# Will this change to a Trainium2 kernel pass its check?

The kernel runs 3 model parts in a row (pythia410, gru, glmedge) on the 8 cores of one Trainium2 chip. It is written with Tile and Bass and kept as a source tree under src/, which a build step joins into one file. The check builds it, runs it in the instruction-level simulator with the race detector on, and compares the outputs with a reference. The source before the change passes.

## The change

~~~diff
--- a/src/common/exchange.py
+++ b/src/common/exchange.py
@@ -1,18 +1,18 @@
 from contextlib import contextmanager
-from src.common import costs
+from src.common import costs, order
 from src.common.types import GROUPS, SIZE
 from src.common.weave import Do
 from src.tuning import CAUTION
 class Exchange:
     def __init__(self, kit):
-        self.kit, self.cc, self.slots, self.sent = kit, None, {}, {}
+        self.kit, self.cc, self.slots, self.sent, self.readers = kit, None, {}, {}, {}
     @contextmanager
     def opened(self, rows):
         outs = list({str(id(tile.tensor)) + str(tile.offset): tile for _, tile in rows}.values())
         with self.kit.tc.collective(replica_groups=GROUPS, shared_outs=outs, sems=len(rows)) as cc:
             self.cc, self.slots = cc, {key: (t, s) for (key, t), s in zip(rows, cc.sems)}
             yield
-    def _send(self, key, src, after, until, caution, pattern):
+    def _send(self, key, src, after, until, caution, pattern, behind=()):
         tile, sem = self.slots[key]
         size = SIZE[tile.dtype]
         for n in tile.shape:
@@ -20,6 +20,8 @@
         yield Do({"POOL": costs.SEND}, after=after, until=until)
         self.cc.remote_dma_broadcast_einops(tile, src, remote_sem=sem, **pattern)
         self.sent[key] = self.cc.last_trigger
+        for one in behind:
+            order.after(self.kit, self.sent[key], one, reason="refill")
         self.cc.wait_inc(sem, 16, acquire=[tile])
         self.kit.post(key, costs.arrival(size) + caution)
     def observe(self, key):
@@ -33,8 +35,10 @@
     def read(self, key, *instructions):
         for one in instructions:
             self.kit.tc.declare_no_dep(one.ins, self.sent[key].ins, reason="the arrivals count the own send")
-    def scatter(self, key, src, after=None, until=(), caution=CAUTION):
-        return self._send(key, src, after, until, caution, dict(rearrange="R (S i) f -> S (R i) f"))
+    def read_last(self, key, instruction):
+        self.readers.setdefault(key, []).append(instruction)
+    def scatter(self, key, src, after=None, until=(), caution=CAUTION, behind=()):
+        return self._send(key, src, after, until, caution, dict(rearrange="R (S i) f -> S (R i) f"), behind)
     def gather(self, key, src, after=None, until=(), caution=CAUTION):
         pieces = src.rearrange_multi_partition("(c i) f -> c i f", c=8)
         return self._send(key, pieces, after, until, caution, dict(repeat="R c i f -> S (R i) (c f)"))
--- a/src/common/stream.py
+++ b/src/common/stream.py
@@ -12,7 +12,7 @@
     def queue(self, name):
         return {"SP": self.kit.nc.sync, "ACT": self.kit.nc.scalar}[name]
     def store(self, out, src):
-        self.kit.nc.sync.dma_start(out=out, in_=src)
+        return self.kit.nc.sync.dma_start(out=out, in_=src)
     def load(self, pairs, queue="SP", piece=PIECE):
         sem = self.ring[self.turn % RING]
         self.turn += 1
--- a/src/glmedge/loads.py
+++ b/src/glmedge/loads.py
@@ -5,7 +5,6 @@
 from src.glmedge import config as c
 from src.glmedge import plan
 from src.pythia410 import config as p
-from src.pythia410.output import BUFFERS
 def pieces(kit):
     ins = kit.ins
     w = lambda n: ins["glmedge_" + n][:, :]
@@ -39,9 +38,6 @@
     kit.spawn(kit.consts.row_sum("e_fold", c.SLOTS, 1.0, [(st.sums, 0)]), rank)
     kit.spawn(order(kit, st), rank)
     kit.spawn(matrices(kit, st, sin), rank)
-    for b in range(8):
-        seen = [("p_sent", b + BUFFERS)] if b + BUFFERS < 10 else []
-        kit.spawn(more_slots(kit, [("e_on_rows", b)], (("p_out", b), ("gx", b), *seen)), rank)
     last = p.BLOCKS - 1
     for name, key in (("e_on_x", "normal"), ("e_on_up", "hidden"), ("e_on_qkv", "projected")):
         kit.spawn(more_slots(kit, [(name, i) for i in range(plan.ROWS[name][1])], ((key, last),)), rank)
--- a/src/glmedge/output.py
+++ b/src/glmedge/output.py
@@ -34,6 +34,8 @@
     kit.copy(last.engine, own[:], acc[:])
     kit.give(*piece.slots)
     yield from kit.exchange.collect("e_final", own[:])
-    yield Do({"SP": costs.ISSUE}, until=("e_final",))
-    kit.stream.store(kit.outs[2][:, :].rearrange("t (b f) -> b t f", b=2), kit.exchange.slots["e_final"][0])
+    yield Do({"SP": 2 * costs.ISSUE}, until=("e_final",))
+    for b in range(2):
+        out = kit.outs[2][:, b * 2 * c.PIECE : (b + 1) * 2 * c.PIECE]
+        kit.stream.store(out, kit.exchange.slots["e_final"][0][b * c.SEQS : (b + 1) * c.SEQS, :])
 
--- a/src/glmedge/plan.py
+++ b/src/glmedge/plan.py
@@ -28,12 +28,11 @@
     "e_mix_t": (256, 1),
     "e_split": (1024, 1),
     "e_final": (2048, 1),
-    "e_piece": (2048, 9),
-    "e_on_rows": (2048, 8, "p_gather", 0),
+    "e_piece": (2048, 16),
     "e_on_x": (2048, 2, "p_x", 0),
     "e_on_up": (2048, 4, "p_up", 0),
     "e_on_qkv": (2048, 3, "p_qkv", 0),
 }
 RINGS = {"e_kt": 3, "e_piece": ROWS["e_piece"][1]}
-SLOTS = [(name, i) for name in ("e_piece", "e_on_rows", "e_on_x", "e_on_up", "e_on_qkv") for i in range(ROWS[name][1])]
+SLOTS = [(name, i) for name in ("e_piece", "e_on_x", "e_on_up", "e_on_qkv") for i in range(ROWS[name][1])]
 
--- a/src/gru/cell.py
+++ b/src/gru/cell.py
@@ -12,6 +12,7 @@
     for j in range(c.TILES):
         one = nc.tensor.matmul(ps[:, j, :], lhsT=rows[:, j * P : (j + 1) * P], rhs=st.odd[:], start=True, stop=True)
         kit.exchange.read(key, one)
+    kit.exchange.read_last(key, one)
     last = yield Do(costs.evac(512), take=("g_x_t",))
     x_t = kit.new("g_x_t", [P, c.TILES, c.ROWS], BF16, last.slots[0])
     kit.copy(last.engine, x_t[:], ps[:])
--- a/src/memory.py
+++ b/src/memory.py
@@ -22,14 +22,16 @@
     "c_flipped": (256, 1),
     "c_mean": (512, 1),
 }
-SCATTERS = p_plan.ROWS["p_scatter"][1]
+BUFFERS = p_plan.ROWS["p_scatter"][1]
+assert p_plan.ROWS["p_gather"][1] == BUFFERS
 ROWS = {**COMMON, **p_plan.ROWS, **g_plan.ROWS, **e_plan.ROWS}
 RINGS = {**p_plan.RINGS, **g_plan.RINGS, **e_plan.RINGS}
 def swapped(kit):
     wide = lambda name, slot: kit.new(name, [P, p.WIDTH], BF16, slot)[:]
-    parts = [wide("p_scatter", i) for i in range(SCATTERS)]
-    rows = [(("p_scatter", b), parts[b % SCATTERS]) for b in range(p.BLOCKS)]
-    rows += [(("p_gather", b), wide("p_gather", b)) for b in range(p.BLOCKS)]
+    rows = []
+    for name in ("p_scatter", "p_gather"):
+        tiles = [wide(name, i) for i in range(BUFFERS)]
+        rows += [((name, b), tiles[b % BUFFERS]) for b in range(p.BLOCKS)]
     states = [kit.new("g_state", [P, g.TILES, g.PAIR, g.ROWS], BF16, i) for i in range(2)]
     rows += [(("g_state", i), states[i // 2 % 2][:, :, i % 2, :]) for i in range(g.STEPS)]
     twice = {n: [wide(n, i) for i in range(2)] for n in ("g_rows", "g_scatter")}
--- a/src/pythia410/output.py
+++ b/src/pythia410/output.py
@@ -16,9 +16,11 @@
     send, slot = yield from rows_out(kit, "p_send", terms, 5, (("mix", b), ("hid", b), "w_down"))
     kit.give(st.mix_t.pop(b)[1], st.hid.pop(b)[1])
     kit.post(("parts", b))
+    before = []
     if b >= BUFFERS:
         yield from kit.exchange.observe(("p_gather", b - BUFFERS))
-    yield from kit.exchange.scatter(("p_scatter", b), send[:], until=(("parts", b),), caution=caution(b))
+        before = kit.exchange.readers.pop(("p_gather", b - BUFFERS))
+    yield from kit.exchange.scatter(("p_scatter", b), send[:], until=(("parts", b),), caution=caution(b), behind=before)
     kit.give(slot)
     kit.post(("p_sent", b))
 def own_rows(kit, st, b):
@@ -44,7 +46,7 @@
     yield from kit.exchange.gather(key, own[:], caution=caution(b))
     kit.give(last.slots[0])
     yield Do({"SP": costs.ISSUE}, until=(key,))
-    kit.stream.store(kit.outs[0][b * P : (b + 1) * P, :], kit.exchange.slots[key][0])
+    kit.exchange.read_last(key, kit.stream.store(kit.outs[0][b * P : (b + 1) * P, :], kit.exchange.slots[key][0]))
     kit.post(("p_out", b))
     kit.post(("stored", b), costs.LATENCY)
 
--- a/src/pythia410/plan.py
+++ b/src/pythia410/plan.py
@@ -37,7 +37,7 @@
     "p_own_xb": (512, 2),
     "p_own": (256, 3),
     "p_scatter": (2048, 3),
-    "p_gather": (2048, 10),
+    "p_gather": (2048, 3),
 }
 RINGS = {name: ROWS[name][1] for name in ("p_x", "p_hat", "p_hat_t", "p_exp", "p_q", "p_mix_t", "p_gelu", "p_hid", "p_send", "p_own_x", "p_own_xb", "p_own")}
 
~~~

## Review

The diff adds the parameter behind and the table readers to Exchange, and shrinks p_gather from 10 buffers to 3. First the whole of src/common/exchange.py, named in the diff: what do observe, read, collect and _send wait on?

~~~text
$ cat -n src/common/exchange.py | sed -n '1,60p'
1	from contextlib import contextmanager
2	from src.common import costs
3	from src.common.types import GROUPS, SIZE
4	from src.common.weave import Do
5	from src.tuning import CAUTION
6	class Exchange:
7	    def __init__(self, kit):
8	        self.kit, self.cc, self.slots, self.sent = kit, None, {}, {}
9	    @contextmanager
10	    def opened(self, rows):
11	        outs = list({str(id(tile.tensor)) + str(tile.offset): tile for _, tile in rows}.values())
12	        with self.kit.tc.collective(replica_groups=GROUPS, shared_outs=outs, sems=len(rows)) as cc:
13	            self.cc, self.slots = cc, {key: (t, s) for (key, t), s in zip(rows, cc.sems)}
14	            yield
15	    def _send(self, key, src, after, until, caution, pattern):
16	        tile, sem = self.slots[key]
17	        size = SIZE[tile.dtype]
18	        for n in tile.shape:
19	            size *= n
20	        yield Do({"POOL": costs.SEND}, after=after, until=until)
21	        self.cc.remote_dma_broadcast_einops(tile, src, remote_sem=sem, **pattern)
22	        self.sent[key] = self.cc.last_trigger
23	        self.cc.wait_inc(sem, 16, acquire=[tile])
24	        self.kit.post(key, costs.arrival(size) + caution)
25	    def observe(self, key):
26	        yield Do({"POOL": 0.05}, until=(key,))
27	        pool = self.kit.nc.gpsimd
28	        pool.keepalive_nop([pool.lower_ap(self.slots[key][0])])
29	    def settle(self, until, keys):
30	        yield Do({"SP": 2.5}, until=until)
31	        sync, rows = self.kit.nc.sync, [self.slots[key][0] for key in keys]
32	        sync.keepalive_nop([sync.lower_ap(row) for row in rows])
33	    def read(self, key, *instructions):
34	        for one in instructions:
35	            self.kit.tc.declare_no_dep(one.ins, self.sent[key].ins, reason="the arrivals count the own send")
36	    def scatter(self, key, src, after=None, until=(), caution=CAUTION):
37	        return self._send(key, src, after, until, caution, dict(rearrange="R (S i) f -> S (R i) f"))
38	    def gather(self, key, src, after=None, until=(), caution=CAUTION):
39	        pieces = src.rearrange_multi_partition("(c i) f -> c i f", c=8)
40	        return self._send(key, pieces, after, until, caution, dict(repeat="R c i f -> S (R i) (c f)"))
41	    def slices(self, key, src, after=None, until=(), caution=CAUTION):
42	        return self._send(key, src, after, until, caution, dict(repeat="R t f -> S t R f"))
43	    def deal(self, key, src, after=None, until=(), caution=CAUTION):
44	        pieces = src.rearrange_multi_partition("(n x) f -> n x f", n=4)
45	        return self._send(key, pieces, after, until, caution, dict(rearrange="R n (S i) f -> S (R n i) f"))
46	    def collect(self, key, src, after=None, until=(), caution=CAUTION):
47	        pieces = src.rearrange_multi_partition("(n y) f -> n y f", n=2)
48	        return self._send(key, pieces, after, until, caution, dict(repeat="R n y f -> S (y R) (n f)"))
~~~

Exchange.observe at lines 25-28 puts a keepalive_nop on gpsimd that takes the tile as operand; _send records cc.last_trigger at line 22 and the wait_inc at 23. The diff passes behind from src/pythia410/output.py. In that file, which observe stands before each send?

~~~text
$ cat -n src/pythia410/output.py | sed -n '1,60p'
1	from src.common import costs
2	from src.common.project import rows_out
3	from src.common.types import ALU, BF16, F32, P
4	from src.common.sums import add_parts
5	from src.common.weave import Do, Moment
6	from src.pythia410 import config as c
7	from src.pythia410 import plan
8	from src.tuning import CAUTION, HASTE
9	BUFFERS = plan.ROWS["p_scatter"][1]
10	def caution(b):
11	    return HASTE if b in (0, 6, 7) else CAUTION
12	def parts(kit, st, b):
13	    def terms():
14	        mix_t, hid = st.mix_t[b][0], st.hid[b][0]
15	        return [(mix_t[:], st.out[:, 0, :], [mix_t, st.out])] + [(hid[:, i, :], st.down[:, i, :], [hid, st.down]) for i in range(c.HIDDEN_TILES)]
16	    send, slot = yield from rows_out(kit, "p_send", terms, 5, (("mix", b), ("hid", b), "w_down"))
17	    kit.give(st.mix_t.pop(b)[1], st.hid.pop(b)[1])
18	    kit.post(("parts", b))
19	    if b >= BUFFERS:
20	        yield from kit.exchange.observe(("p_gather", b - BUFFERS))
21	    yield from kit.exchange.scatter(("p_scatter", b), send[:], until=(("parts", b),), caution=caution(b))
22	    kit.give(slot)
23	    kit.post(("p_sent", b))
24	def own_rows(kit, st, b):
25	    piece = yield Do({"SP": costs.ISSUE}, until=("pid",), take=("p_own_x",))
26	    x = kit.new("p_own_x", [P, P], BF16, piece.slots[0])
27	    kit.stream.load([(x, x[:], kit.ins["pythia410_x"][kit.own(b * P, c.OWN), :].rearrange("i (c f) -> c i f", f=P))])
28	    last = yield Do({"POOL": costs.pool(P)}, after=Moment(piece.end + costs.LATENCY), until=("p_bias_sum",), take=("p_own_xb",))
29	    out = kit.new("p_own_xb", [P, P], F32, last.slots[0])
30	    kit.nc.gpsimd.tensor_tensor(out[:], x[:], st.bias_sum[:], ALU.add)
31	    kit.give(*piece.slots)
32	    st.xb[b] = out, last.slots[0]
33	    kit.post(("xb", b))
34	def finish(kit, st, b):
35	    nc, key = kit.nc, ("p_gather", b)
36	    piece = yield Do({"PE": costs.pe(P, 8)}, until=(("p_scatter", b), ("xb", b), "c_halves"), take=("bank",))
37	    acc = kit.bank(piece.slots[0], [P, P], F32)
38	    add_parts(kit, acc, ("p_scatter", b), kit.sum_rows)
39	    last = yield Do({"DVE": costs.dve(P)}, take=("p_own",))
40	    own = kit.new("p_own", [P, P], BF16, last.slots[0])
41	    xb, slot = st.xb.pop(b)
42	    nc.vector.tensor_tensor(own[:], acc[:], xb[:], ALU.add)
43	    kit.give(piece.slots[0], slot)
44	    yield from kit.exchange.gather(key, own[:], caution=caution(b))
45	    kit.give(last.slots[0])
46	    yield Do({"SP": costs.ISSUE}, until=(key,))
47	    kit.stream.store(kit.outs[0][b * P : (b + 1) * P, :], kit.exchange.slots[key][0])
48	    kit.post(("p_out", b))
49	    kit.post(("stored", b), costs.LATENCY)
~~~

observe at src/pythia410/output.py:20 waits until the p_gather key is posted, and the store at 46-47 waits until the same key. The diff also touches src/gru/cell.py. Which keys do its matmuls read, and after which posts?

~~~text
$ cat -n src/gru/cell.py | sed -n '1,50p'
1	from src.common import costs
2	from src.common.types import ACT, ALU, BF16, F32, P
3	from src.common.weave import Do
4	from src.gru import config as c
5	from src.tuning import HASTE
6	def drive(kit, st, i):
7	    nc, key = kit.nc, ("p_gather", i)
8	    u, s = divmod(i, c.PAIR)
9	    piece = yield Do({"PE": costs.pe(c.ROWS, 8)}, until=(key, "g_first"), take=("bank",))
10	    ps = kit.bank(piece.slots[0], [P, c.TILES, c.ROWS], F32)
11	    rows = kit.exchange.slots[key][0]
12	    for j in range(c.TILES):
13	        one = nc.tensor.matmul(ps[:, j, :], lhsT=rows[:, j * P : (j + 1) * P], rhs=st.odd[:], start=True, stop=True)
14	        kit.exchange.read(key, one)
15	    last = yield Do(costs.evac(512), take=("g_x_t",))
16	    x_t = kit.new("g_x_t", [P, c.TILES, c.ROWS], BF16, last.slots[0])
17	    kit.copy(last.engine, x_t[:], ps[:])
18	    kit.give(piece.slots[0])
19	    kit.post(("gx", i))
20	    before = (("drive", i - 1),) if s else ()
21	    piece = yield Do({"PE": costs.pe(c.ROWS, 27)}, until=(("g_in", 2), "g_bias", *before), take=() if s else ("hold",))
22	    if s == 0:
23	        st.units[u] = kit.bank(7, [P, 4, c.PAIR, c.ROWS], F32), piece.slots[0]
24	    acc = st.units[u][0]
25	    for gate in range(3):
26	        out = acc[:, gate, s, :]
27	        for j in range(c.TILES):
28	            first = s + gate + j == 0
29	            nc.tensor.matmul(out, lhsT=st.w_in[:, gate, j, :], rhs=x_t[:, j, :], start=first, stop=False, skip_group_check=True)
30	        bias = st.bias[:, gate * P : (gate + 1) * P]
31	        nc.tensor.matmul(out, lhsT=bias, rhs=kit.consts.first[:, 0 : c.ROWS], start=False, stop=False, skip_group_check=True)
32	    kit.give(*last.slots)
33	    kit.post(("drive", i))
34	def step(kit, st, i):
35	    nc = kit.nc
36	    u, s = divmod(i, c.PAIR)
37	    yield Do({"PE": costs.pe(c.ROWS, 24)}, until=(("drive", i), ("g_state", i - 1), ("g_back", 2)))
38	    acc, hold = st.units[u]
39	    state = kit.exchange.slots["g_state", i - 1][0] if i else st.first
40	    for gate in range(3):
41	        for j in range(c.TILES):
42	            last = j == c.TILES - 1
43	            one = nc.tensor.matmul(acc[:, 1 + gate, s, :], lhsT=st.w_back[:, gate, j, :], rhs=state[:, j, :], start=False, stop=last, skip_group_check=True)
44	            if i:
45	                kit.exchange.read(("g_state", i - 1), one)
46	    kit.post(("step", i))
47	    yield Do({"ACT": costs.act(P)})
48	    rz = kit.new("g_gates", [P, 2, c.ROWS], F32)
49	    nc.scalar.activation(rz[:], acc[:, 1:3, s, :], ACT.Tanh, scale=0.5)
50	    reset, inner, fresh, kept, minus, kept_half = (kit.new("g_small", [P, c.ROWS], F32)[:] for _ in range(6))
~~~

Not yet shown is what else names p_gather, or the order helper that the new send uses. A grep of src for p_gather, exchange.read, the order function and the keys around them: who else reads or places p_gather, and where is order.after defined?

~~~text
$ grep -rnE 'p_gather|p_scatter|e_on_rows|gather_x|def after|import.*order|BUFFERS|SCATTERS|exchange\.read|"p_out"|"gx"|"p_sent"|"stored"' src
src/gru/tail.py:11:    piece = yield Do({"SP": costs.ISSUE_OWN}, until=(("stored", 2 * u), ("stored", 2 * u + 1)), take=("g_res",))
src/gru/tail.py:24:            kit.exchange.read(("g_state", c.PAIR * u + s), one)
src/gru/tail.py:36:    kit.exchange.read(("g_mixed", u), one)
src/gru/cell.py:7:    nc, key = kit.nc, ("p_gather", i)
src/gru/cell.py:14:        kit.exchange.read(key, one)
src/gru/cell.py:19:    kit.post(("gx", i))
src/gru/cell.py:45:                kit.exchange.read(("g_state", i - 1), one)
src/schedule.py:81:        keys = [("p_scatter", b) for b in range(p.BLOCKS - 1)] + [("g_state", i) for i in range(g.STEPS)]
src/schedule.py:83:        kit.spawn(kit.exchange.settle((*keys, ("p_out", p.BLOCKS - 2)), keys), 99)
src/common/sums.py:7:        kit.exchange.read(key, one)
src/common/stream.py:1:from src.common import costs, order
src/common/order.py:2:def after(kit, later, earlier, reason="pace"):
src/memory.py:25:SCATTERS = p_plan.ROWS["p_scatter"][1]
src/memory.py:30:    parts = [wide("p_scatter", i) for i in range(SCATTERS)]
src/memory.py:31:    rows = [(("p_scatter", b), parts[b % SCATTERS]) for b in range(p.BLOCKS)]
src/memory.py:32:    rows += [(("p_gather", b), wide("p_gather", b)) for b in range(p.BLOCKS)]
src/pythia410/output.py:9:BUFFERS = plan.ROWS["p_scatter"][1]
src/pythia410/output.py:19:    if b >= BUFFERS:
src/pythia410/output.py:20:        yield from kit.exchange.observe(("p_gather", b - BUFFERS))
src/pythia410/output.py:21:    yield from kit.exchange.scatter(("p_scatter", b), send[:], until=(("parts", b),), caution=caution(b))
src/pythia410/output.py:23:    kit.post(("p_sent", b))
src/pythia410/output.py:35:    nc, key = kit.nc, ("p_gather", b)
src/pythia410/output.py:36:    piece = yield Do({"PE": costs.pe(P, 8)}, until=(("p_scatter", b), ("xb", b), "c_halves"), take=("bank",))
src/pythia410/output.py:38:    add_parts(kit, acc, ("p_scatter", b), kit.sum_rows)
src/pythia410/output.py:48:    kit.post(("p_out", b))
src/pythia410/output.py:49:    kit.post(("stored", b), costs.LATENCY)
src/pythia410/plan.py:4:    "p_out": (2048, 1),
src/pythia410/plan.py:39:    "p_scatter": (2048, 3),
src/pythia410/plan.py:40:    "p_gather": (2048, 10),
src/pythia410/loads.py:38:    st.out = kit.new("p_out", [P, 1, c.WIDTH], BF16)
src/glmedge/plan.py:32:    "e_on_rows": (2048, 8, "p_gather", 0),
src/glmedge/plan.py:38:SLOTS = [(name, i) for name in ("e_piece", "e_on_rows", "e_on_x", "e_on_up", "e_on_qkv") for i in range(ROWS[name][1])]
src/glmedge/loads.py:8:from src.pythia410.output import BUFFERS
src/glmedge/loads.py:43:        seen = [("p_sent", b + BUFFERS)] if b + BUFFERS < 10 else []
src/glmedge/loads.py:44:        kit.spawn(more_slots(kit, [("e_on_rows", b)], (("p_out", b), ("gx", b), *seen)), rank)
~~~

That grep placed order.after at src/common/order.py:2 and a spawn in src/schedule.py; the earlier read of src/gru/cell.py has drive, at lines 7-9, waiting for a p_gather key as observe does. In src/schedule.py, pointed to by its line 81, in which order and rank are drive, finish and parts spawned?

~~~text
$ cat -n src/schedule.py | sed -n '1,80p'
1	from src import memory
2	from src.common.kit import Kit
3	from src.common.report import report
4	from src.common.types import BF16, F32, P
5	from src.common.weave import Do
6	from src.glmedge import attend as e_attend
7	from src.glmedge import config as e
8	from src.glmedge import loads as e_loads
9	from src.glmedge import output as e_output
10	from src.glmedge import query
11	from src.gru import cell, tail
12	from src.gru import config as g
13	from src.gru import loads as g_loads
14	from src.pythia410 import attend, hidden, loads, output, project
15	from src.pythia410 import config as p
16	from src import tuning as t
17	REPORT = True
18	def pythia410(kit):
19	    st = loads.start(kit, 0)
20	    for b in range(p.BLOCKS):
21	        rank = t.BLOCK * b
22	        kit.spawn(project.normalize(kit, st, b), rank + t.NORMALIZE)
23	        kit.spawn(project.qkv(kit, st, b), rank + t.QKV)
24	        kit.spawn(hidden.hidden(kit, st, b), rank + t.HIDDEN)
25	        kit.spawn(attend.attend(kit, st, b, rank + t.ATTEND), rank + t.ATTEND)
26	        kit.spawn(output.parts(kit, st, b), rank + t.PARTS)
27	        kit.spawn(output.own_rows(kit, st, b), rank + t.OWN)
28	        kit.spawn(output.finish(kit, st, b), t.STEP if b < g.STEPS else rank + t.FINISH)
29	def warm_up(kit):
30	    piece = yield Do({"PE": 4.0}, until=("c_ones",), take=("bank",))
31	    acc = kit.bank(piece.slots[0], [P, P], F32)
32	    for i in range(60):
33	        kit.nc.tensor.matmul(acc[:], lhsT=kit.consts.ones[:], rhs=kit.consts.ones[:], start=True, stop=True)
34	    yield Do({"ACT": 0.3})
35	    junk = kit.new("p_mix", [P, P], BF16)
36	    kit.nc.scalar.copy(junk[:], acc[:])
37	    kit.give(*piece.slots)
38	def gru(kit):
39	    st = g_loads.start(kit, 1.0)
40	    st.states = kit.states
41	    for i in range(g.STEPS):
42	        kit.spawn(cell.drive(kit, st, i), t.STEP)
43	        kit.spawn(cell.step(kit, st, i), t.STEP)
44	    for u in range(g.UNITS):
45	        rank = t.UNITS[u]
46	        kit.spawn(tail.residual(kit, st, u), rank)
47	        kit.spawn(tail.mixed(kit, st, u), rank)
48	        kit.spawn(tail.mlp(kit, st, u), rank)
49	def glmedge(kit):
50	    st = e_loads.start(kit, t.GLM_LOADS)
51	    st.kt = {}
52	    kit.spawn(query.blank(kit, st), t.GLM)
53	    for n in range(e.HALF // 4):
54	        kit.spawn(e_attend.flip_keys(kit, st, n), t.GLM)
55	    x = lambda: kit.exchange.slots["g_final", 0][0][0 : e.SEQS, :]
56	    def front():
57	        yield from query.normalize(kit, st, x, (("g_final", 0), "e_matrices", "e_pick", "e_blank"))
58	        yield from query.project(kit, st)
59	        heads = yield from query.turn(kit, st)
60	        yield from query.place(kit, st, heads)
61	        weight = yield from e_attend.weights(kit, st)
62	        yield from e_attend.mix(kit, st, weight)
63	        yield from e_output.parts(kit, st, x)
64	        yield from e_output.finish(kit, st)
65	    kit.spawn(front(), t.GLM)
66	def run(tc, ins, outs):
67	    kit = Kit(tc, ins, outs, memory.ROWS, memory.RINGS)
68	    kit.sum_rows = [kit.new("c_sum", [P, 32], BF16) for _ in range(2)]
69	    kit.sum_rows_whole = [kit.new("c_whole", [P, 32], BF16) for _ in range(2)]
70	    kit.mean_of_pieces, sixteen = kit.new("c_mean", [P, P], F32), kit.new("c_sixteen", [P, 16], BF16)
71	    with kit.exchange.opened(memory.swapped(kit)), tc.manual_schedule():
72	        kit.spawn(kit.consts.stage(), -20.0)
73	        kit.spawn(kit.consts.row_sum("c_halves", p.OWN, 0.5, [(kit.sum_rows[0], 0), (kit.sum_rows[1], 16)]), 4)
74	        kit.spawn(kit.consts.row_sum("c_wholes", g.OWN, 1.0, [(kit.sum_rows_whole[0], 0), (kit.sum_rows_whole[1], 16), (sixteen, 0)]), 14)
75	        kit.spawn(kit.consts.piece_mean(kit.mean_of_pieces, sixteen), 15)
76	        kit.spawn(kit.find_core(), 0.15)
77	        kit.spawn(warm_up(kit), 0.0)
78	        pythia410(kit)
79	        gru(kit)
80	        glmedge(kit)
~~~

The grep placed order.after at src/common/order.py:2 and the diff calls it with the send trigger as later and the reader as earlier. In src/common/order.py, does the helper create a synchronising dependency or a mere scheduling order?

~~~text
$ cat -n src/common/order.py | sed -n '1,30p'
1	from concourse import mybir
2	def after(kit, later, earlier, reason="pace"):
3	    info = mybir.DependencyInfo(mybir.DependencyClass.Sync, mybir.DependencyReason.DATA)
4	    kit.tc.add_manual_dep(later.ins, earlier.ins.name, info, reason=reason)
~~~

The emission order needs the weave rule and the ranks. A grep of src for the class and methods of the weave and for the tuning constants PARTS, STEP, BLOCK, FINISH, HASTE and CAUTION: where is the next step chosen, and with which ranks?

~~~text
$ grep -rnE 'def (spawn|post|give|run|step|weave|pick|ready|more_slots)|class (Do|Moment|Weave)|^(PARTS|STEP|BLOCK|FINISH|HASTE|CAUTION|GLM|GLM_LOADS|UNITS|OWN|HIDDEN|ATTEND|QKV|NORMALIZE)\b|g_first|^GROUPS|^ *(BLOCKS|STEPS|SEQS|PIECE|SLOTS) *=|e_final' src
src/gru/config.py:1:STEPS = 8
src/gru/config.py:7:UNITS = STEPS // PAIR
src/gru/config.py:8:OWN = 16
src/gru/cell.py:9:    piece = yield Do({"PE": costs.pe(c.ROWS, 8)}, until=(key, "g_first"), take=("bank",))
src/gru/cell.py:34:def step(kit, st, i):
src/gru/loads.py:58:        kit.post("g_first")
src/schedule.py:66:def run(tc, ins, outs):
src/common/section.py:14:    def run(self, steps):
src/common/stream.py:6:PIECE = 1024
src/common/weave.py:4:class Moment(float):
src/common/weave.py:10:class Do:
src/common/weave.py:36:class Weave:
src/common/weave.py:40:    def spawn(self, stage, rank, after=START):
src/common/weave.py:43:    def post(self, key, delay=0.0):
src/common/weave.py:45:    def give(self, *slots):
src/common/weave.py:79:    def run(self):
src/common/types.py:9:GROUPS = [list(range(CORES))]
src/memory.py:41:    return rows + [("e_split", kit.new("e_split", [P, e.PIECE], BF16)[:]), ("e_final", kit.new("e_final", [2 * e.SEQS, 2 * e.PIECE], BF16)[:])]
src/pythia410/config.py:2:BLOCKS = 10
src/pythia410/config.py:9:OWN = 16
src/tuning.py:2:BLOCK = 10.0
src/tuning.py:3:NORMALIZE, QKV, HIDDEN, ATTEND, PARTS, OWN, FINISH = -15.0, 6.0, 3.0, -2.0, 18.0, 10.0, 13.0
src/tuning.py:4:CAUTION, HASTE = 2.0, 0.2
src/tuning.py:5:STEP = -5.0
src/tuning.py:6:UNITS = (25.0, -4.0, 85.0, -4.0)
src/tuning.py:7:GLM_LOADS, GLM = 52.0, 92.0
src/glmedge/config.py:1:SEQS = 48
src/glmedge/config.py:11:PIECE = 512
src/glmedge/config.py:16:PARTS = 4
src/glmedge/config.py:17:SLOTS = 32
src/glmedge/output.py:36:    yield from kit.exchange.collect("e_final", own[:])
src/glmedge/output.py:37:    yield Do({"SP": costs.ISSUE}, until=("e_final",))
src/glmedge/output.py:38:    kit.stream.store(kit.outs[2][:, :].rearrange("t (b f) -> b t f", b=2), kit.exchange.slots["e_final"][0])
src/glmedge/plan.py:30:    "e_final": (2048, 1),
src/glmedge/plan.py:38:SLOTS = [(name, i) for name in ("e_piece", "e_on_rows", "e_on_x", "e_on_up", "e_on_qkv") for i in range(ROWS[name][1])]
src/glmedge/loads.py:49:def more_slots(kit, slots, until):
src/glmedge/loads.py:77:def pickers(kit, st, rank):
~~~

src/tuning.py gives STEP -5.0, BLOCK 10.0 and PARTS 18.0, so drive outranks or underranks parts by a rule in the weave; e_final is 96 by 1024 (src/memory.py:41), and two row halves match the two column halves of 1024 in the diff. In src/common/weave.py, what gives a step's earliest start?

~~~text
$ cat -n src/common/weave.py | sed -n '1,80p'
1	from src.common.costs import handoff
2	from src.tuning import SLACK
3	LATE = 1e9
4	class Moment(float):
5	    def __new__(cls, time, engine=None, origin=None):
6	        self = super().__new__(cls, time)
7	        self.engine, self.origin = engine, origin
8	        return self
9	START = Moment(0.0)
10	class Do:
11	    def __init__(self, costs, after=None, until=(), take=(), behind=None):
12	        self.costs, self.after, self.until, self.take, self.behind = costs, after, until, take, behind
13	class Piece:
14	    def __init__(self, engine, end, slots, behind):
15	        self.engine, self.end, self.slots, self.behind = engine, end, slots, behind
16	class Slot:
17	    def __init__(self, ring, index):
18	        self.ring, self.index, self.time = ring, index, START
19	class Shared:
20	    def __init__(self, kit, tile, slot, readers):
21	        self.kit, self.tile, self.slot, self.readers = kit, tile, slot, readers
22	    def done(self):
23	        self.readers -= 1
24	        if not self.readers:
25	            self.kit.give(self.slot)
26	class Countdown:
27	    def __init__(self, kit, key, left):
28	        self.kit, self.key, self.left = kit, key, left
29	    def one_done(self):
30	        self.left -= 1
31	        if not self.left:
32	            self.kit.post(self.key)
33	class Task:
34	    def __init__(self, stage, rank, after):
35	        self.stage, self.rank, self.last, self.do = stage, rank, after, None
36	class Weave:
37	    def __init__(self, rings):
38	        self.rings = {name: [Slot(name, i) for i in range(n)] for name, n in rings.items()}
39	        self.free, self.posted, self.tasks, self.now, self.log = {}, {}, [], START, []
40	    def spawn(self, stage, rank, after=START):
41	        self.tasks.append(Task(stage, rank, after))
42	        self._advance(self.tasks[-1], None)
43	    def post(self, key, delay=0.0):
44	        self.posted[key] = Moment(self.now + delay, origin=self.now.origin) if delay else self.now
45	    def give(self, *slots):
46	        for slot in slots:
47	            slot.time = self.now
48	            self.rings[slot.ring].append(slot)
49	    def _advance(self, task, value):
50	        try:
51	            task.do = task.stage.send(value)
52	        except StopIteration:
53	            self.tasks.remove(task)
54	    def _needs(self, task):
55	        do = task.do
56	        if any(key not in self.posted for key in do.until):
57	            return None
58	        needs = {str(key): self.posted[key] for key in do.until} | {"after": task.last if do.after is None else do.after}
59	        for ring in set(do.take):
60	            slots, count = sorted((s.time for s in self.rings[ring]), key=float), do.take.count(ring)
61	            if len(slots) < count:
62	                return None
63	            needs["slot of " + ring] = slots[count - 1]
64	        return needs
65	    def _start(self, task):
66	        do, needs, starts = task.do, self._needs(task), []
67	        if needs is None:
68	            return LATE, "", 0.0
69	        for engine, us in do.costs.items():
70	            start = max([self.free.get(engine, START)] + [m + handoff(getattr(m, "engine", None), engine) for m in needs.values()])
71	            starts.append((start + us, start, engine, us))
72	        _, start, engine, us = min(starts)
73	        return start, engine, us
74	    def busy(self):
75	        total = {}
76	        for engine, start, end, *_ in self.log:
77	            total[engine] = total.get(engine, 0.0) + end - start
78	        return total
79	    def run(self):
80	        while self.tasks:
~~~

The previous grep placed the g_first post at src/gru/loads.py:58, which drive awaits together with the p_gather key. In that file, what does the post of g_first wait on?

~~~text
$ cat -n src/gru/loads.py | sed -n '20,90p'
20	    weights = [(("g_in", i), one) for i, one in enumerate(load)] + [(("g_back", i), one) for i, one in enumerate(more)]
21	    kit.spawn(stream.flow(weights, until=("pid", "up", ("up", "bias"))), rank)
22	    h0, own = kit.new("g_h0", [c.ROWS, c.WIDTH], BF16), kit.new("g_h0_own", [c.ROWS, P], BF16)
23	    stream.add(rank + 0.1, "g_h0", lambda: (h0, h0[:], w("h0")), lambda: (own, own[:], w("h0")[:, kit.own(0, P)]), until=("pid",))
24	    first_state(kit, st, h0, own, rank)
25	    st.w_o = kit.new("g_out", [P, c.TILES, P], BF16)
26	    load = [lambda: (st.w_o, st.w_o[:], w("w_o").rearrange("(j p) n -> p j n", p=P))]
27	    more = [lambda: (st.bias_o, st.bias_o[0:1, :], v("b_o").unsqueeze(0))]
28	    (gain, one), (shift, two) = (stream.column("g_gains", v(n), c.TILES) for n in ("g_m", "b_m"))
29	    raw, three = stream.row("g_raw", [v("b_mup")], c.HIDDEN_TILES * P)
30	    st.bias_down = kit.new("g_bias_down", [P, P], BF16)
31	    pieces = v("b_mdown").rearrange("(c f) -> c f", f=P)[:, None, :].to_broadcast([8, c.OWN, P])
32	    last = lambda: (st.bias_down, st.bias_down[:], pieces)
33	    stream.add(rank + 12, "g_small", *more, *one, *two, *three, last, until=("g_zero",))
34	    st.up = kit.new("g_up", [P, c.TILES, c.HIDDEN_TILES * P], BF16)
35	    up, ups = (lambda t: lambda j: t[:, j, :])(st.up), w("w_mup").rearrange("(p j) n -> p j n", j=c.TILES)
36	    st.down, downs = stream.deep("g_down", w("w_mdown"), c.HIDDEN_TILES, c.WIDTH)
37	    weights = [("g_out", load[0])] + [(("g_up_raw", j), lambda j=j: (st.up, st.up[:, j : j + 4, :], ups[:, j : j + 4, :])) for j in (0, 4)]
38	    kit.spawn(stream.flow(weights + [(("g_down", i), one) for i, one in enumerate(downs)]), rank + 12)
39	    st.bias_up = kit.new("g_bias_up", [P, c.HIDDEN_TILES * P], BF16)
40	    raws = (("g_up_raw", 0), ("g_up_raw", 4), "g_small")
41	    kit.spawn(fold.bias(kit, "g_up", st.bias_up, up, shift, raw[:], raws), rank + 12)
42	    kit.spawn(fold.scale(kit, "g_up", up, up, gain, (("g_up", "bias"),)), rank + 12)
43	    return st
44	def first_state(kit, st, h0, own, rank):
45	    nc, ident = kit.nc, kit.consts.identity
46	    st.half = kit.new("g_half", [P, c.ROWS], F32)
47	    st.odd = kit.new("g_odd", [P, c.ROWS], BF16)
48	    def zero():
49	        yield Do({"POOL": 1.0})
50	        nc.gpsimd.memset(st.bias[:], 0.0)
51	        st.bias_o = kit.new("g_bias_o", [P, P], BF16)
52	        nc.gpsimd.memset(st.bias_o[:], 0.0)
53	        kit.post("g_zero")
54	    def turn():
55	        yield Do({"POOL": 0.3}, until=("c_ones",))
56	        ones = kit.consts.ones[:, 0 : c.ROWS]
57	        nc.gpsimd.affine_select(st.odd[:], ones, [[-2, c.ROWS]], ALU.is_equal, 0.0, base=-1, channel_multiplier=1)
58	        kit.post("g_first")
59	        piece = yield Do({"PE": costs.pe(c.ROWS, 9)}, until=("g_h0", "c_identity"), take=("bank", "bank"))
60	        ps, mine = (kit.bank(slot, [P, n, c.ROWS], BF16) for slot, n in zip(piece.slots, (c.TILES, 1)))
61	        for j in range(c.TILES):
62	            nc.tensor.transpose(ps[:, j, :], h0[:, j * P : (j + 1) * P], ident[0 : c.ROWS, 0 : c.ROWS])
63	        nc.tensor.transpose(mine[:, 0, :], own[:], ident[0 : c.ROWS, 0 : c.ROWS])
64	        yield Do({"DVE": costs.dve16(512) + 0.2})
65	        st.first = kit.new("g_h0_t", [P, c.TILES, c.ROWS], BF16)
66	        nc.vector.tensor_copy(st.first[:], ps[:])
67	        nc.vector.tensor_scalar(st.half[:], mine[:, 0, :], 0.5, None, ALU.mult)
68	        kit.give(*piece.slots)
69	        kit.post(("g_state", -1))
70	    kit.spawn(zero(), rank)
71	    kit.spawn(turn(), rank)
~~~

g_first needs just c_ones (src/gru/loads.py:55-58), so the first step of drive awaits the p_gather key, a bank and PE; _start at src/common/weave.py:65-73 gives its earliest start. The method run begins at line 79. Does rank or start time decide emission between drive, store and observe, once the key is posted?

~~~text
$ cat -n src/common/weave.py | sed -n '79,125p'
79	    def run(self):
80	        while self.tasks:
81	            starts = [(*self._start(task), i) for i, task in enumerate(self.tasks)]
82	            first = min(starts)[0]
83	            if first >= LATE:
84	                waits = [(t.rank, t.do.costs, [k for k in t.do.until if k not in self.posted], t.do.take) for t in self.tasks]
85	                raise RuntimeError(f"nothing can go on: {waits}")
86	            _, start, i, engine, us = min((self.tasks[i].rank, s, i, e, us) for s, e, us, i in starts if s <= first + SLACK)
87	            task, taken = self.tasks[i], []
88	            waits = self._needs(task) | {"engine": self.free.get(engine, START)}
89	            why = max(waits, key=lambda k: waits[k] + (0 if k == "engine" else handoff(getattr(waits[k], "engine", None), engine)))
90	            cause = why, getattr(waits[why], "origin", None)
91	            for ring in task.do.take:
92	                slot = min(self.rings[ring], key=lambda s: (s.time, s.index))
93	                self.rings[ring].remove(slot)
94	                taken.append(slot)
95	            self.now = self.free[engine] = Moment(start + us, engine, len(self.log))
96	            self.log.append((engine, start, self.now, task.rank, task.stage.__name__, *cause))
97	            own, other = self.now, None
98	            if task.do.behind:
99	                begins = [(max(self.free.get(e, START), start + late), us, e) for e, (late, us) in task.do.behind.items()]
100	                begin, us, other = min(begins, key=lambda x: x[0] + x[1])
101	                self.now = self.free[other] = Moment(begin + us, other, len(self.log))
102	                self.log.append((other, begin, self.now, task.rank, task.stage.__name__, "behind", len(self.log) - 1))
103	            task.last = self.now
104	            self._advance(task, Piece(engine, own, taken, other))
105	        return self.now
~~~

The run method at src/common/weave.py:81-86 takes the lowest rank among starts within SLACK, so drive and store (rank -5) precede an observe unless PE, SP or a bank is late. The orders hang on cc.last_trigger from src/common/exchange.py:22. A grep of lib: does one broadcast make one trigger?

~~~text
$ grep -rnE 'last_trigger|def add_manual_dep|def remote_dma_broadcast_einops|def _?trigger|trigger_dma|def wait_inc|def declare_no_dep|def keepalive_nop' lib/concourse
(library or docs, not printed)
~~~

Nothing so far has shown the durations of an arrival, a send and a PE piece behind the emission order of src/common/weave.py:81-86, nor the slot numbering of src/glmedge/loads.py in the diff. A grep of src for the cost definitions, SLACK, bank counts, p ring sizes and more_slots: how long are an arrival, a send and a PE piece?

~~~text
$ grep -rnE '^(SEND|ISSUE|ISSUE_OWN|LATENCY|SLACK)|def (arrival|pe|pool|handoff|evac|dve|act|more_slots)\b|^    return .*(size|us|/ )|"bank":|"hold":|"p_(send|hid|mix_t|own|exp|x|hat)":|SLOTS|e_piece|last_trigger|order\.after' src
src/common/costs.py:1:def handoff(source, target):
src/common/costs.py:5:def pe(columns, times=1):
src/common/costs.py:6:    return times * max(0.038, columns / 1830 + 0.001)
src/common/costs.py:9:def act(n):
src/common/costs.py:11:def dve(n):
src/common/costs.py:14:    return 0.14 + n * 0.00107 / mode
src/common/costs.py:15:def pool(n):
src/common/costs.py:18:SEND = 0.08
src/common/costs.py:19:ISSUE, LATENCY, RATE = 0.47, 2.2, 230_000.0
src/common/costs.py:21:ISSUE_OWN = 0.8
src/common/costs.py:22:def arrival(bytes_per_core):
src/common/costs.py:23:    return 3.4 + bytes_per_core / 105_000.0
src/common/costs.py:24:def evac(n, bits=32):
src/common/kit.py:14:        self.weave = Weave({"bank": SHARED, **rings})
src/common/stream.py:40:                order.after(self.kit, dma, self.issued[-DEPTH])
src/common/exchange.py:22:        self.sent[key] = self.cc.last_trigger
src/pythia410/plan.py:11:    "p_x": (2048, 2),
src/pythia410/plan.py:12:    "p_hat": (2048, 1),
src/pythia410/plan.py:25:    "p_exp": (5120, 2),
src/pythia410/plan.py:30:    "p_mix_t": (256, 3),
src/pythia410/plan.py:32:    "p_hid": (1024, 2),
src/pythia410/plan.py:33:    "p_send": (2048, 2),
src/pythia410/plan.py:38:    "p_own": (256, 3),
src/build.py:20:    return SRC.parent / (module.replace(".", "/") + ".py")
src/tuning.py:1:SLACK = 0.0
src/glmedge/query.py:31:            rows, j = slice(g * c.SLOTS, (g + 1) * c.SLOTS), c.PARTS * r + g
src/glmedge/query.py:82:    cells = st.qz[:].rearrange("p l (i n) -> p l i n", n=c.SLOTS + c.HEADS)[:, :, :, 0 : c.HEADS]
src/glmedge/query.py:91:    st.hat_t = kit.new("e_hat_t", [P, c.TILES, c.SLOTS], BF16)
src/glmedge/query.py:97:    st.qz = kit.new("e_qz", [P, c.LANES, c.TURNS * (c.SLOTS + c.HEADS)], BF16)
src/glmedge/config.py:17:SLOTS = 32
src/glmedge/output.py:10:            rows = acc[n * c.SLOTS : (n + 1) * c.SLOTS, :]
src/glmedge/plan.py:31:    "e_piece": (2048, 9),
src/glmedge/plan.py:37:RINGS = {"e_kt": 3, "e_piece": ROWS["e_piece"][1]}
src/glmedge/plan.py:38:SLOTS = [(name, i) for name in ("e_piece", "e_on_rows", "e_on_x", "e_on_up", "e_on_qkv") for i in range(ROWS[name][1])]
src/glmedge/loads.py:16:            name, index = plan.SLOTS[slot.index]
src/glmedge/loads.py:30:    kit.spawn(stream.flow(pieces(kit), "e_piece", until=(("g_down", 1),)), rank)
src/glmedge/loads.py:38:    st.sums = kit.new("e_sums", [P, c.SLOTS], BF16)
src/glmedge/loads.py:39:    kit.spawn(kit.consts.row_sum("e_fold", c.SLOTS, 1.0, [(st.sums, 0)]), rank)
src/glmedge/loads.py:49:def more_slots(kit, slots, until):
src/glmedge/loads.py:51:    kit.give(*(Slot("e_piece", plan.SLOTS.index(slot)) for slot in slots))
(44 lines in all)
~~~

The last lines gave the terms: arrival is 3.4 plus bytes over 105000 (src/common/costs.py:22-23), SEND 0.08, SLACK 0.0; no PE piece of a whole block was shown. The lib grep pointed to lib/concourse/tile.py:638, 715, 952-1008, whose text stays unread, so whether one broadcast makes one trigger is open. Does the check accept the shared p_gather buffers?

## Verdict

1. The change cuts p_gather from 10 buffers to 3, gives e_piece 16 slots, drops e_on_rows and splits the e_final store. Before, each p_gather block had its own tile.
2. Remote overwrite: gather b may land on a peer still reading gather b-3. finish waits for p_scatter b (output.py:36) before gather b; GROUPS is one group of all cores (types.py:9), and wait_inc takes 16 (exchange.py:23). Scatter b's trigger now waits, by a Sync dependency (order.py:3-4), for the b-3 readers: the store and the last drive matmul. PE order likely covers the earlier matmuls.
3. Weightiest risk: pop sees only readers already emitted, and no until key forces that. Drive and the store of blocks 0 to 7 rank -5, and weave.py:86 takes the lowest rank among earliest starts. For 262144 bytes an arrival is 3.4 + 2.5 = 5.9, with caution at most 2.0, twice per block: 15.8 plus finish. Three blocks likely take 30 (BLOCK 10.0 is a rank step, not a measured time), so drive likely precedes observe. This is not proved and stays open.
4. Deadlock: readers are emitted before the trigger that waits for them, so no cycle is likely.
5. Trigger: a broadcast with several triggers would leave earlier ones unordered; tile.py was not read. Whether a broadcast has several triggers is open.
6. Slots: loads.py:16 and 51 index SLOTS, so numbering follows. Placement was not read; 2048 times 7 moves from p_gather to e_piece.
7. e_final is 96 by 1024 (memory.py:41); the halves match. Likely passes.

Forecast: passes.

## The check

~~~text
tile_stack_pythia410_gru_glmedge.py: 42 modules, 1816 lines
Relative error of output 0 in the simulator: 3.591e-03
Relative error of output 1 in the simulator: 4.843e-03
Relative error of output 2 in the simulator: 6.053e-03
1 passed
~~~

## What the pass rests on

The check passed, so each pop found at least one recorded reader; whether both always stood there, and why the reuse stays ordered, is not shown by the pass. The earlier grep pointed to lib/concourse/tile.py:638 for last_trigger and manual edges. In the text around it, does Tile itself guard a shared buffer's reuse?

~~~text
$ cat -n lib/concourse/tile.py | sed -n '600,675p'
(library or docs, not printed)
~~~

The same grep pointed to lib/concourse/tile.py:727 for wait_inc and 952-1008 for the broadcast. Does the broadcast make one trigger?

~~~text
$ cat -n lib/concourse/tile.py | sed -n '952,1012p'
(library or docs, not printed)
~~~

lib/concourse/tile.py:952-1009 showed one trigger per broadcast; exchange.py:21 passes no local_sem. The diff's store is in src/common/stream.py. In that file, does any later load or pacing order wait for a store's completion and so order scatter b without the behind loop?

~~~text
$ cat -n src/common/stream.py | sed -n '1,60p'
1	from src.common import costs, order
2	from src.common.types import BF16, P
3	from src.common.weave import Do, Moment
4	RING = 12
5	DEPTH = 2
6	PIECE = 1024
7	class Stream:
8	    def __init__(self, kit):
9	        self.kit, self.turn = kit, 0
10	        self.issued, self.ends, self.slots = [], [0.0] * 4, {}
11	        self.ring = [kit.tc.alloc_semaphore(f"load{i}") for i in range(RING)]
12	    def queue(self, name):
13	        return {"SP": self.kit.nc.sync, "ACT": self.kit.nc.scalar}[name]
14	    def store(self, out, src):
15	        return self.kit.nc.sync.dma_start(out=out, in_=src)
16	    def load(self, pairs, queue="SP", piece=PIECE):
17	        sem = self.ring[self.turn % RING]
18	        self.turn += 1
19	        with self.kit.tc.tile_critical(done={(sem, 16 * len(pairs)): [tile for tile, _, _ in pairs]}):
20	            for _, out, src in pairs:
21	                self.queue(queue).dma_start(out=out, in_=src, max_dma_last_dim=piece).then_inc(sem, 16)
22	    def stage(self, key, loads, until=(), queue="SP", ring=None, piece=PIECE, late=0.0):
23	        take = (ring,) if ring else ()
24	        issue = costs.ISSUE_OWN if "pid" in until else costs.ISSUE
25	        done = yield Do({queue: issue * len(loads)}, until=until, take=take)
26	        pairs = [load(*done.slots) for load in loads]
27	        self.load(pairs, queue, piece)
28	        size = sum(out.nbytes() if callable(out.nbytes) else out.nbytes for _, out, _ in pairs)
29	        yield Do({"DMA": size / costs.RATE})
30	        self.kit.post(key, costs.LATENCY + late)
31	    def flow(self, pieces, ring=None, until=()):
32	        issue = costs.ISSUE_OWN if "pid" in until else costs.ISSUE
33	        for i, (key, load) in enumerate(pieces):
34	            after = Moment(max(self.ends[-DEPTH], self.ends[-1] - costs.LATENCY))
35	            piece = yield Do({"SP": issue}, until=until if i == 0 else (), after=after, take=(ring,) if ring else ())
36	            tile, out, src = load(*piece.slots)
37	            self.slots[key] = tile, *piece.slots
38	            dma = self.kit.nc.sync.dma_start(out=out, in_=src, max_dma_last_dim=PIECE)
39	            if len(self.issued) >= DEPTH:
40	                order.after(self.kit, dma, self.issued[-DEPTH])
41	            self.issued.append(dma)
42	            size = out.nbytes() if callable(out.nbytes) else out.nbytes
43	            last = yield Do({"DMA": size / costs.RATE})
44	            self.ends.append(last.end + costs.LATENCY)
45	            self.kit.post(key, costs.LATENCY + costs.MARGIN)
46	    def add(self, rank, key, *loads, **how):
47	        self.kit.spawn(self.stage(key, loads, **how), rank)
48	    def wide(self, name, srcs, ktiles, cols):
49	        out = self.kit.new(name, [P, len(srcs), ktiles, cols], BF16)
50	        cut = lambda s: s.rearrange("(p j) n -> p j n", j=ktiles)
51	        return out, [lambda i=i, s=s: (out, out[:, i, :, :], cut(s)) for i, s in enumerate(srcs)]
52	    def deep(self, name, src, ktiles, cols):
53	        out = self.kit.new(name, [P, ktiles, cols], BF16)
54	        return out, [lambda j=j: (out, out[:, j, :], src[j * P : (j + 1) * P, :]) for j in range(ktiles)]
55	    def column(self, name, src, ktiles):
56	        out = self.kit.new(name, [P, ktiles], BF16)
57	        return out, [lambda: (out, out[:], src.rearrange("(p j) -> p j", j=ktiles))]
58	    def row(self, name, srcs, size):
59	        out = self.kit.new(name, [1, len(srcs) * size], BF16)
60	        return out, [lambda i=i, s=s: (out, out[:, i * size : (i + 1) * size], s.unsqueeze(0)) for i, s in enumerate(srcs)]
~~~

The class text in lib/concourse/tile.py:600-666 said that readiness of data is stated through the arguments acquire= and acquire_for_writing= of wait_inc; wait_inc itself, at line 727, is unread. Which instructions wait for the arrivals of a shared buffer, and does any of them wait for the buffer's local readers?

~~~text
$ cat -n lib/concourse/tile.py | sed -n '727,800p'
(library or docs, not printed)
~~~

stream.py:14-15 shows the store as a plain dma_start, and lines 39-40 pace loads of flow alone, so nothing read there orders a later send behind it. By the wait_inc docstring, a core's own later accesses to a buffer named in acquire= are held until the arrivals; whether its readers hold back a peer is left to a run. With the behind loop taken away, does the race detector find the overwrite?

The behind loop in Exchange._send makes the trigger of scatter b wait for this core's store and drive matmul of gather b-3. A peer may send gather b only after scatter b of every core has arrived, so this wait is what tells peers that the buffer is free. Without it, observe still waits for the arrival of gather b-3, but not for its readers; a peer's gather b then writes a tile that this core's store may still be reading, with nothing ordering the two, and the race detector should report it.

~~~diff
--- a/src/common/exchange.py
+++ b/src/common/exchange.py
@@ -20,8 +20,6 @@
         yield Do({"POOL": costs.SEND}, after=after, until=until)
         self.cc.remote_dma_broadcast_einops(tile, src, remote_sem=sem, **pattern)
         self.sent[key] = self.cc.last_trigger
-        for one in behind:
-            order.after(self.kit, self.sent[key], one, reason="refill")
         self.cc.wait_inc(sem, 16, acquire=[tile])
         self.kit.post(key, costs.arrival(size) + caution)
     def observe(self, key):
~~~

Likely a data race: RaceCondition between a peer's remote write of a later p_gather block and this core's output store (or drive matmul) reading the block three earlier in the same buffer; the build itself likely succeeds.

~~~text
tile_stack_pythia410_gru_glmedge.py: 42 modules, 1814 lines
E   concourse.bass_interp.WorkerRaceCondition: Worker process crashed during simulation: 1 (exit code 1), 2 (exit code 1), 3 (exit code 1), 5 (exit code 1), 6 (exit code 1), 7 (exit code 1), 8 (exit code 1)
E   Worker 1 raised bass_rust.RaceCondition: Multi-core race on p_gather_116: prior op issued by core 0, current op issued by core 3 (detected on core 0)
E   WRITE(p_gather_116) without proper synchronization with prior op READ(p_gather_116) that updates DMAHW2_88 to 48, but this WRITE only waited on DMAHW2_88 >= 32. The prior op is SDMA packets on HWDGE queue of SP (qSPDynamicHW) engines 0,1,2,3,4,5,6,7,8,9,10,11,12,13,14,15 (#52 on engine 0).
E   Prior Instruction I-1320 :  SP DMACopy wait:S[DMAHOSTGEN2_88]>=16 out=[dt.bfloat16@out_0_set:[[1024, 128], [1, 1024]]] in=[dt.bfloat16@p_gather_116_set:[[1024, 128], [1, 1024]]] queue=qSPDynamicHW mode=Copy oob_is_err=True cce_op=AluOpType.bypass single_packet=False ant_dge_precooked=True  update:S[DMAHW2_88]+=16 layer=timed_kernel
E   Current Instruction I-2208 :  PL RemoteDMABroadcastHostgenTriggerAnt wait:S[DVE_88]>=222 out=[dt.bfloat16@p_gather_116_set:[[1024, 128], [1, 1024]]] in=[dt.bfloat16@p_own_2165_set:[[128, 128], [1, 128]]] contiguous_bytes=256 remote_sem=135 remote_sem_name=collective_13_88 local_sem_update=SyncUpdate(sync_type='semaphore', id=184, ant_name='DMAHOSTGEN1_88', update_mode='sem-add-imm', update_value=16, update_reg=None) src_stride_d=0 src_stride_i=4194304 src_stride_j=262144 dst_stride_s=4194304 dst_stride_i=256 dst_stride_j=262144 dim_i=8 dim_j=16 dst_shared=False cce=0 cce_dtype=0 replica_group_size=8 port_peer_only=False  layer=timed_kernel
E   Prior READ AP: PhysicalAccessPattern(ap=[[1024, 128], [1, 1024]], offset=0, dtype=dt.bfloat16, dynamic_ap_info=None, memref='p_gather_116', memsetref='p_gather_116_set', shape_register=None, bass_ap=None)
E   Current WRITE AP: PhysicalAccessPattern(ap=[[1024, 16], [128, 8], [1, 128]], offset=49152, dtype=dt.bfloat16, dynamic_ap_info=None, memref='p_gather_116', memsetref='p_gather_116_set', shape_register=None, bass_ap=None)
E   Shadow view of prior READ:726
E   Shadow view of current WRITE:691
E   Prior Instruction Traceback:
E     File "test_sim_stack_pythia410_gru_glmedge.py", line 1161, in test_tile_stack_pythia410_gru_glmedge
E       _rtest()
E     File "test_sim_stack_pythia410_gru_glmedge.py", line 867, in test_tile_stack_pythia410_gru_glmedge
E       _ret = tile_stack_pythia410_gru_glmedge_kernel(tc, ins, outs)
E     File "src/main.py:8, in tile_stack_pythia410_gru_glmedge_kernel
E       schedule__run(tc, ins, outs)
E     File "src/schedule.py:84, in schedule__run
E       end = kit.weave.run()
E     File "src/common/weave.py:104, in run
E       self._advance(task, common_weave__Piece(engine, own, taken, other))
E     File "src/common/weave.py:51, in _advance
E       task.do = task.stage.send(value)
E     File "src/pythia410/output.py:49, in pythia410_output__finish
E       kit.exchange.read_last(key, kit.stream.store(kit.outs[0][b * common_types__P : (b + 1) * common_types__P, :], kit.exchange.slots[key][0]))
E     File "src/common/stream.py:15, in store
E       return self.kit.nc.sync.dma_start(out=out, in_=src)
E   Current Instruction Traceback:
E     File "test_sim_stack_pythia410_gru_glmedge.py", line 1161, in test_tile_stack_pythia410_gru_glmedge
E       _rtest()
E     File "test_sim_stack_pythia410_gru_glmedge.py", line 867, in test_tile_stack_pythia410_gru_glmedge
E       _ret = tile_stack_pythia410_gru_glmedge_kernel(tc, ins, outs)
E     File "src/main.py:8, in tile_stack_pythia410_gru_glmedge_kernel
E       schedule__run(tc, ins, outs)
E     File "src/schedule.py:84, in schedule__run
E       end = kit.weave.run()
E     File "src/common/weave.py:104, in run
E       self._advance(task, common_weave__Piece(engine, own, taken, other))
E     File "src/common/weave.py:51, in _advance
E       task.do = task.stage.send(value)
E     File "src/pythia410/output.py:46, in pythia410_output__finish
...
E       trigger = self.tc.nc.gpsimd.remote_dma_broadcast_einops(
E     File "concourse/bass.py", line 830, in remote_dma_broadcast_einops
E   (The other workers' errors are in this exception's `raised`, and on stderr.)
1 failed
~~~

## Why

With three p_gather tiles for ten blocks, a peer's gather b lands in the tile that held block b-3. In src/pythia410/output.py, finish sends as gather b what it computes from p_scatter b. The behind loop in src/common/exchange.py makes the trigger of scatter b depend on the recorded readers of gather b-3. Without that loop, the race detector reported a RaceCondition on p_gather_116: core 3's gather write waited for DMAHW2_88 >= 32, while core 0's SP store raises it to 48. That run removed the orders behind store and drive matmul together, so it does not isolate the matmul's.

In these runs, reuse of a p_gather tile held with the scatter ordered behind its recorded readers and raced with only the arrival observed; the source before gave each block its own tile.

Read before the verdict: src/common/exchange.py:1-60, src/pythia410/output.py:1-60, src/gru/cell.py:1-50, src/schedule.py:1-80, src/common/order.py:1-30, src/common/weave.py:1-80, src/gru/loads.py:20-90, src/common/weave.py:79-125.
